# Will this change to a Trainium2 kernel pass its check?

The kernel runs 3 model parts in a row (tinystar, lstm, stablelm) on the 8 cores of one Trainium2 chip. It is written with Tile and Bass and kept as a source tree under src/, which a build step joins into one file. The check builds it, runs it in the instruction-level simulator with the race detector on, and compares the outputs with a reference. The source before the change passes.

## The change

~~~diff
--- a/src/duet.py
+++ b/src/duet.py
@@ -37,20 +37,20 @@
     def pieces(self):
         low, high = (0, 1), (2, 3)
         return (
-            (self.pump(2), self.second_drive, self.own_inputs(0), self.turn(2)),
-            (self.pump(2), self.by_step(2), self.by_step(3), self.own_inputs(1), self.drive(1, low), self.drive(1, high), self.turn(2)),
-            (self.pump(2), self.project(0), self.first_rows, self.turn(3)),
-            (self.pump(2), self.by_step(4), self.by_step(5), self.own_inputs(2), self.drive(2, low), self.drive(2, high), self.statistics, self.turn(1)),
-            (self.pump(2), self.turned, self.by_step(6), self.turn(3)),
-            (self.pump(2), self.by_step(7), self.own_inputs(3), self.drive(3, low), self.drive(3, high), self.turn(1)),
-            (self.pump(2), self.qkv(0), self.project(1), self.turn(2)),
-            (self.pump(2), self.qkv(1), self.project(2), self.turn(2)),
+            (self.pump(1), self.second_drive, self.own_inputs(0), self.turn(2)),
+            (self.pump(1), self.by_step(2), self.by_step(3), self.own_inputs(1), self.drive(1, low), self.drive(1, high), self.turn(2)),
+            (self.pump(1), self.by_step(4), self.project(0), self.first_rows, self.turn(3)),
+            (self.pump(1), self.by_step(5), self.own_inputs(2), self.drive(2, low), self.drive(2, high), self.statistics, self.turn(1)),
+            (self.pump(1), self.turned, self.by_step(6), self.turn(3)),
+            (self.pump(1), self.by_step(7), self.own_inputs(3), self.drive(3, low), self.drive(3, high), self.turn(1)),
+            (self.qkv(0), self.project(1), self.turn(2)),
+            (self.qkv(1), self.project(2), self.turn(2)),
         )
     def sends(self):
         ls, sl, gather = self.ls, self.sl, self.exchange.gather
         inputs = lambda n: lambda: start.send_inputs(ls, self.exchange, n)
         rows = lambda i: lambda: self.outputs.rows(self.exchange, ls, i)
-        return ((inputs(2), inputs(3)), (inputs(4), inputs(5)), (lambda: gather(sl.x[:], ls.first[:]), inputs(6)), (inputs(7),), (rows(0),), (),
+        return ((inputs(2), inputs(3)), (inputs(4),), (lambda: gather(sl.x[:], ls.first[:]), inputs(5)), (inputs(6),), (inputs(7),), (rows(0),),
                 (rows(1),), (rows(2),))
     def run(self, x, outputs):
         self.outputs = outputs
~~~

## Review

The diff alters pieces and sends in src/duet.py: pump drops from 2 to 1 in six steps and goes in the last two, by_step(4) moves one slot earlier, three input sends and rows(0) move one slot later. What do pump, by_step, turn, own_inputs and run do in that file, and how do pieces and sends pair up?

~~~text
$ cat -n src/duet.py | sed -n '1,80p'
1	from src.common import norm
2	from src.common.order import Section
3	from src.lstm import cell, project, start, steps
4	from src.stablelm import attend, heads, load, output
5	class Duet:
6	    def __init__(self, lanes, arena, c, ls, sl, keys, stream, exchange):
7	        self.lanes, self.arena, self.c, self.ls, self.sl, self.stream, self.exchange = lanes, arena, c, ls, sl, stream, exchange
8	        self.keys = keys
9	        self.own = [lanes.dma(f"own{i}") for i in range(5)]
10	    def turn(self, n):
11	        return lambda s: self.keys.turn(s, n)
12	    def pump(self, n):
13	        return lambda s: self.stream.pump(s, n)
14	    def drive(self, i, quarters, step=(0, 1)):
15	        return lambda s: cell.drive(s, self.arena, self.c, self.ls, i, quarters, step)
16	    def second_drive(self, s):
17	        s.pe.wait(s.dve, s.dve.n)
18	        self.drive(0, range(4), (1,))(s)
19	    def by_step(self, n):
20	        return lambda s: s.give(("inputs", n // 2), s.dve, cell.by_step(s, s.dve, self.ls, n // 2, n % 2))
21	    def own_inputs(self, i):
22	        def piece(s):
23	            s.sp.wait(s.dve, s.dve.n)
24	            project.own_columns(s, self.c, self.ls, i, self.own[i])
25	        return piece
26	    def project(self, i):
27	        return lambda s: project.pair(s, self.arena, self.c, self.ls, i, 7)
28	    def first_rows(self, s):
29	        project.first_rows(s, self.arena, self.c, self.ls, 6)
30	    def statistics(self, s):
31	        heads.statistics(s, self.sl)
32	        load.own_input(s, self.c, self.sl, self.own[4])
33	    def turned(self, s):
34	        heads.turned(s, self.arena, self.c, self.sl)
35	    def qkv(self, part):
36	        return lambda s: heads.project(s, self.arena, self.c, self.sl, part)
37	    def pieces(self):
38	        low, high = (0, 1), (2, 3)
39	        return (
40	            (self.pump(2), self.second_drive, self.own_inputs(0), self.turn(2)),
41	            (self.pump(2), self.by_step(2), self.by_step(3), self.own_inputs(1), self.drive(1, low), self.drive(1, high), self.turn(2)),
42	            (self.pump(2), self.project(0), self.first_rows, self.turn(3)),
43	            (self.pump(2), self.by_step(4), self.by_step(5), self.own_inputs(2), self.drive(2, low), self.drive(2, high), self.statistics, self.turn(1)),
44	            (self.pump(2), self.turned, self.by_step(6), self.turn(3)),
45	            (self.pump(2), self.by_step(7), self.own_inputs(3), self.drive(3, low), self.drive(3, high), self.turn(1)),
46	            (self.pump(2), self.qkv(0), self.project(1), self.turn(2)),
47	            (self.pump(2), self.qkv(1), self.project(2), self.turn(2)),
48	        )
49	    def sends(self):
50	        ls, sl, gather = self.ls, self.sl, self.exchange.gather
51	        inputs = lambda n: lambda: start.send_inputs(ls, self.exchange, n)
52	        rows = lambda i: lambda: self.outputs.rows(self.exchange, ls, i)
53	        return ((inputs(2), inputs(3)), (inputs(4), inputs(5)), (lambda: gather(sl.x[:], ls.first[:]), inputs(6)), (inputs(7),), (rows(0),), (),
54	                (rows(1),), (rows(2),))
55	    def run(self, x, outputs):
56	        self.outputs = outputs
57	        lanes, arena, c, ls, sl = self.lanes, self.arena, self.c, self.ls, self.sl
58	        start.turned(lanes, arena, c, ls, x, self.exchange)
59	        start.start_state(lanes, arena, c, ls)
60	        for n, (pieces, sends) in enumerate(zip(self.pieces(), self.sends())):
61	            steps.run(lanes, arena, c, ls, n, self.exchange, self.turn(3), pieces, sends)
62	            if n == 3:
63	                norm.power(lanes, c, sl, self.exchange.cc.last_trigger)
64	        outputs.tokens(self.exchange, ls)
65	        with Section(lanes, "last_rows") as s:
66	            queries = heads.rotate(s, self.sl)
67	            self.qkv(2)(s)
68	            self.keys.turn(s, 2)
69	            heads.spread(s, self.arena, self.c, self.sl, queries)
70	            self.stream.pump(s, len(self.stream.loads) - self.stream.sent)
71	            self.keys.turn(s, 32 - self.keys.next)
72	            self.project(3)(s)
73	        outputs.rows(self.exchange, ls, 3)
74	        outputs.store(0)
75	        with Section(lanes, "decode") as s:
76	            d = attend.Decode(s, arena, c, sl)
77	            d.prepare()
78	            for g in range(4):
79	                d.scores(g)
80	            for g in range(4):
~~~

The lines show pieces and sends zipped per step n into steps.run, with by_step giving the key ("inputs", n // 2) and drive coming from src/lstm/cell.py. The pair n // 2 = 2, by_step(4) and by_step(5), is now split over two steps. What do cell.by_step and cell.drive read, write and take?

~~~text
$ cat -n src/lstm/cell.py | sed -n '1,75p'
1	from src.common.types import P, Act, Alu
2	from src.lstm.config import CELL, FORGET, FT, IN, KT, OUT, PER, PITCH, SEQS
3	def gates_of(arena, i):
4	    return arena.bank(2 * (i % 2), 2)
5	def fold(s, p):
6	    both = p.w_in[:, 0:2, :]
7	    s.dve.mark(s.lanes.nc.vector.tensor_tensor(both, both, p.w_in[:, FT:KT, :], Alu.add))
8	    s.done(s.dve, p.w_in)
9	def by_step(s, lane, p, i, t):
10	    src = p.xt[2 * i + t]
11	    view = src[:].rearrange("p r (f b) -> p f b r", f=FT)
12	    do = {s.dve: s.lanes.nc.vector.tensor_copy, s.act: s.lanes.nc.scalar.copy, s.pool: s.lanes.nc.gpsimd.tensor_copy}[lane]
13	    n = lane.mark(do(p.xs[i][:, t].rearrange("p f (b r) -> p f b r", r=8), view))
14	    s.done(lane, p.xs[i], src)
15	    return n
16	def drive(s, arena, c, p, i, quarters, steps=(0, 1)):
17	    nc, gates = s.lanes.nc, gates_of(arena, i)
18	    s.claim(s.pe, ("inputs", i), ("gates", i % 2))
19	    for q in quarters:
20	        out = gates[:, q * PITCH + steps[0] * SEQS:q * PITCH + (steps[-1] + 1) * SEQS]
21	        for k in range(FT):
22	            nc.tensor.matmul(out, lhsT=p.w_in[:, k, q * P:(q + 1) * P], rhs=p.xs[i][:, steps[0]:steps[-1] + 1, k, :], start=i > 0 and q % 2 == 0 and k == 0, stop=False,
23	                             skip_group_check=True)
24	        last = nc.tensor.matmul(out, lhsT=p.b_in[:, q * P:(q + 1) * P], rhs=c.ones[:, 0:len(steps) * SEQS], start=False, stop=False,
25	                                skip_group_check=True)
26	    s.pe.mark(last)
27	    s.done(s.pe, p.w_in, p.b_in, p.xs[i], c.ones, arena.pairs[i % 2])
28	def back(s, arena, p, i, t, state):
29	    nc, gates = s.lanes.nc, gates_of(arena, i)
30	    for q in (IN, FORGET, OUT, CELL):
31	        at = q * PITCH + t * SEQS
32	        for k in range(KT):
33	            last = nc.tensor.matmul(gates[:, at:at + SEQS], lhsT=p.w_back[:, k, q * P:(q + 1) * P], rhs=state[:, k, :], start=i + t == 0 and q % 2 == 0 and k == 0,
34	                                    stop=k == KT - 1, skip_group_check=True)
35	            if q == IN and k == 0:
36	                first = s.pe.mark(last)
37	    s.done(s.pe, p.w_back, arena.pairs[i % 2])
38	    return first, s.pe.mark(last)
39	def advance(s, arena, p, i, t, ready):
40	    nc, gates = s.lanes.nc, gates_of(arena, i)
41	    view = gates.rearrange("p (q n) -> p q n", n=PITCH)[:, :, t * SEQS:(t + 1) * SEQS]
42	    old, new = p.cell[t], p.cell[1 - t]
43	    s.act.wait(s.pe, ready)
44	    sig = s.act.mark(nc.scalar.activation(p.gate[:, 0:3, :], view[:, 0:3, :], Act.Sigmoid))
45	    tan = s.act.mark(nc.scalar.activation(p.gate[:, CELL, :], view[:, CELL, :], Act.Tanh))
46	    s.give(("gates", i % 2), s.act, tan)
47	    s.hand(s.act, arena.pairs[i % 2])
48	    s.dve.wait(s.act, sig)
49	    s.dve.mark(nc.vector.tensor_tensor(p.prod[:, 1, :], p.gate[:, FORGET, :], old[:], Alu.mult))
50	    s.dve.wait(s.act, tan)
51	    s.dve.mark(nc.vector.tensor_tensor(p.prod[:, 0, :], p.gate[:, IN, :], p.gate[:, CELL, :], Alu.mult))
52	    s.dve.wait_self()
53	    n = s.dve.mark(nc.vector.tensor_tensor(new[:], p.prod[:, 0, :], p.prod[:, 1, :], Alu.add))
54	    s.act.wait(s.dve, n)
55	    n = s.act.mark(nc.scalar.activation(p.prod[:, 0, :], new[:], Act.Tanh))
56	    s.dve.wait(s.act, n)
57	    s.hand(s.act, p.gate, p.prod, new)
58	    s.dve.mark(nc.vector.tensor_tensor(p.send[t][:], p.gate[:, OUT, :], p.prod[:, 0, :], Alu.mult))
59	    s.hand(s.dve, p.send[t])
60	    s.hand(s.dve, p.gate, p.prod, *p.cell, skip=1)
~~~

by_step copies p.xt[2 * i + t] to p.xs[i] with done and no wait at lines 9 to 15, and drive claims ("inputs", i) and ("gates", i % 2) on pe at line 18. Section comes from src/common/order.py. Does a claim see a give from an earlier section, and do two gives add up or replace each other?

~~~text
$ cat -n src/common/order.py | sed -n '1,80p'
1	class Lane:
2	    def __init__(self, engine, sem):
3	        self.engine, self.sem, self.n, self.seen = engine, sem, 0, {}
4	    def mark(self, inst, by=1):
5	        inst.then_inc(self.sem, by)
6	        self.n += by
7	        return self.n
8	    def wait(self, other, n):
9	        if n > self.seen.get(other, 0):
10	            self.engine.wait_ge(other.sem, n)
11	            self.seen[other] = n
12	    def wait_self(self):
13	        self.wait(self, self.n)
14	class Lanes:
15	    def __init__(self, tc):
16	        nc = tc.nc
17	        self.tc, self.nc = tc, nc
18	        self.pe = Lane(nc.tensor, tc.alloc_semaphore("lane_pe"))
19	        self.act = Lane(nc.scalar, tc.alloc_semaphore("lane_act"))
20	        self.dve = Lane(nc.vector, tc.alloc_semaphore("lane_dve"))
21	        self.pool = Lane(nc.gpsimd, tc.alloc_semaphore("lane_pool"))
22	        self.sp = Lane(nc.sync, None)
23	        self.dmas = []
24	    def dma(self, name):
25	        lane = Lane(None, self.tc.alloc_semaphore(name))
26	        self.dmas.append(lane)
27	        return lane
28	class Section:
29	    def __init__(self, lanes, name):
30	        self.lanes, self.name, self.keys, self.credits, self.arrivals = lanes, name, {}, {}, {}
31	        self.ends, self.hands = {}, []
32	        self.pe, self.act, self.dve, self.pool, self.sp = lanes.pe, lanes.act, lanes.dve, lanes.pool, lanes.sp
33	    def _all(self):
34	        return [self.pe, self.act, self.dve, self.pool, self.sp, *self.lanes.dmas]
35	    def __enter__(self):
36	        for lane in self._all():
37	            lane.n, lane.seen = 0, {}
38	        self.guard = self.lanes.tc.tile_critical(name=self.name, done=self.keys)
39	        self.guard.__enter__()
40	        return self
41	    def done(self, lane, *tensors):
42	        self.ends.setdefault(lane, {}).update((t.name, t) for t in tensors)
43	    def hand(self, lane, *tensors, skip=0):
44	        self.hands.append((lane, lane.n + skip, tensors))
45	    def give(self, what, lane, n=None):
46	        self.credits.setdefault(what, []).append((lane, lane.n if n is None else n))
47	    def claim(self, lane, *what):
48	        for one in what:
49	            for other, n in self.credits.pop(one, ()):
50	                lane.wait(other, n)
51	    def arrived(self, lane, tensor):
52	        for dma, n in self.arrivals.get(tensor.name, ()):
53	            lane.wait(dma, n)
54	    def load(self, lane, out, in_, *tensors, engine=None, run=None):
55	        cap = {"max_dma_last_dim": run} if run else {}
56	        n = lane.mark((engine or self.lanes.nc.sync).dma_start(out=out, in_=in_, **cap), 16)
57	        if tensors:
58	            self.done(lane, *tensors)
59	        return n
60	    def __exit__(self, *args):
61	        if args[0] is None:
62	            for lane, n, tensors in self.hands:
63	                self.keys.setdefault((lane.sem, min(n, lane.n)), []).extend(t[:] for t in tensors)
64	            for lane in self._all():
65	                if lane.n:
66	                    self.keys.setdefault((lane.sem, lane.n), []).extend(t[:] for t in self.ends.get(lane, {}).values())
67	        return self.guard.__exit__(*args)
~~~

Section.credits starts empty at line 30 and gives append at line 46, so the two by_step gives add up only in one section; across sections the done map (line 38) stands in. steps.run is called from src/duet.py line 61. Does a step hold one section, and do sends fall before or after it?

~~~text
$ cat -n src/lstm/steps.py | sed -n '1,70p'
1	from src.common.order import Section
2	from src.lstm import cell
3	def run(lanes, arena, c, p, n, exchange, wait, pieces, after):
4	    i, t = divmod(n, 2)
5	    with Section(lanes, f"step{n}") as s:
6	        if n == 0:
7	            state = p.h0t
8	            first, ready = cell.back(s, arena, p, 0, 0, state)
9	            wait(s)
10	            ready, _ = (cell.by_step(s, s.dve, p, 0, k) for k in range(2))
11	            s.pe.wait(s.dve, ready)
12	            cell.drive(s, arena, c, p, 0, range(4), (0,))
13	            first = ready = s.pe.n
14	            s.done(s.pe, state)
15	        else:
16	            state = p.state[(n - 1) // 2]
17	            first, ready = cell.back(s, arena, p, i, t, state[:, (n - 1) % 2])
18	            s.hand(s.pe, state)
19	        cell.advance(s, arena, p, i, t, ready)
20	        s.sp.wait(s.pe, first)
21	        for piece in pieces:
22	            piece(s)
23	    exchange.gather(p.state[i][:, t], p.send[t][:])
24	    for piece in after:
25	        piece()
~~~

Each step is one Section, and sends follow its end, after the state gather at line 23, so by_step(4) and by_step(5) now read what went out right after the step before. Open hazards: missing stream loads for qkv or turn, reuse of xt or xs, gather order or counts. Where are stream, xt, xs, pump and arrivals set?

~~~text
$ grep -rnE 'pump|\.sent\b|\.loads\b|\bxt\b|\bxs\b|arrivals|arrived|send_inputs|class .*(Stream|Keys|Exchange)|def turn\b|def gather|last_trigger|Duet\(' src
src/duet.py:10:    def turn(self, n):
src/duet.py:12:    def pump(self, n):
src/duet.py:13:        return lambda s: self.stream.pump(s, n)
src/duet.py:40:            (self.pump(2), self.second_drive, self.own_inputs(0), self.turn(2)),
src/duet.py:41:            (self.pump(2), self.by_step(2), self.by_step(3), self.own_inputs(1), self.drive(1, low), self.drive(1, high), self.turn(2)),
src/duet.py:42:            (self.pump(2), self.project(0), self.first_rows, self.turn(3)),
src/duet.py:43:            (self.pump(2), self.by_step(4), self.by_step(5), self.own_inputs(2), self.drive(2, low), self.drive(2, high), self.statistics, self.turn(1)),
src/duet.py:44:            (self.pump(2), self.turned, self.by_step(6), self.turn(3)),
src/duet.py:45:            (self.pump(2), self.by_step(7), self.own_inputs(3), self.drive(3, low), self.drive(3, high), self.turn(1)),
src/duet.py:46:            (self.pump(2), self.qkv(0), self.project(1), self.turn(2)),
src/duet.py:47:            (self.pump(2), self.qkv(1), self.project(2), self.turn(2)),
src/duet.py:51:        inputs = lambda n: lambda: start.send_inputs(ls, self.exchange, n)
src/duet.py:63:                norm.power(lanes, c, sl, self.exchange.cc.last_trigger)
src/duet.py:70:            self.stream.pump(s, len(self.stream.loads) - self.stream.sent)
src/tinystar/start.py:39:        stream.pump(s, 2)
src/tinystar/ffn.py:13:            s.arrived(s.pe, weights[k // 6])
src/tinystar/ffn.py:50:        stream.pump(s, loads[0])
src/tinystar/ffn.py:64:        stream.pump(s, loads[1])
src/tinystar/attend.py:64:    def turn(self, g, j):
src/tinystar/attend.py:140:        stream.pump(s, loads)
src/schedule.py:19:    first, second = tinystar_load.loads(ins, ts, 0), tinystar_load.loads(ins, ts, 1)
src/schedule.py:27:    w_back, w_in, h0a, h0b, c0, *rest = lstm_load.loads(ins, c, ls)
src/schedule.py:41:    buffers = [*(t[:] for t in (*ts.kvall, *ls.xt, *ls.state, sl.x, *sl.mixall, sl.y2all)), *outputs.buffers()]
src/schedule.py:51:        Duet(lanes, arena, c, ls, sl, keys, stream, exchange).run(ts.x, outputs)
src/common/norm.py:19:def turn(s, c, bank, ps, tiles, ready):
src/common/stream.py:26:class Stream:
src/common/stream.py:30:        self.loads, self.sent = [], 0
src/common/stream.py:32:        self.loads += loads
src/common/stream.py:33:    def pump(self, s, n=1):
src/common/stream.py:34:        for load in self.loads[self.sent:self.sent + n]:
src/common/stream.py:35:            lane = self.rings[self.sent % RING]
src/common/stream.py:41:            s.arrivals.setdefault(load.tensor.name, []).append((lane, lane.n))
src/common/stream.py:42:            self.sent += 1
src/common/order.py:30:        self.lanes, self.name, self.keys, self.credits, self.arrivals = lanes, name, {}, {}, {}
src/common/order.py:51:    def arrived(self, lane, tensor):
src/common/order.py:52:        for dma, n in self.arrivals.get(tensor.name, ()):
src/common/exchange.py:2:class Exchange:
src/common/exchange.py:13:    def gather(self, every, mine, pattern="R p f -> S p R f"):
src/lstm/start.py:28:        send_inputs(p, exchange, n)
src/lstm/start.py:29:def send_inputs(p, exchange, n):
(54 lines in all)
~~~

The grep placed Stream in src/common/stream.py lines 26 to 42, its list in src/schedule.py lines 19 to 51, and a call of arrived in src/tinystar/ffn.py. It did not show where xt and xs are allocated. What loads does the stream carry, in what order, at what point does Duet start, and which names lie in the exchange buffers?

~~~text
$ cat -n src/schedule.py | sed -n '1,65p'
1	from src.common.arena import Arena
2	from src.common.consts import Consts
3	from src.common.exchange import Exchange
4	from src.common.order import Lanes, Section
5	from src.common.stream import Stream
6	from src.duet import Duet
7	from src.outputs import Outputs
8	from src.lstm import load as lstm_load
9	from src.lstm.config import STEPS
10	from src.lstm.plan import Plan as LstmPlan
11	from src.stablelm import load as stablelm_load
12	from src.stablelm.keys import Keys
13	from src.stablelm.plan import Plan as StablelmPlan
14	from src.tinystar import layers as tinystar
15	from src.tinystar import load as tinystar_load
16	from src.tinystar.plan import Plan as TinystarPlan
17	SENDS = 2 + STEPS + STEPS + 1 + 1 + STEPS // 2 + 2 + 1
18	def all_loads(ins, c, ts, ls, sl):
19	    first, second = tinystar_load.loads(ins, ts, 0), tinystar_load.loads(ins, ts, 1)
20	    halves = stablelm_load.cache(sl.keys, ins["stablelm_k_past"], 2)
21	    keys = [halves[i:i + 2] for i in range(0, len(halves), 2)]
22	    values = stablelm_load.cache(sl.values, ins["stablelm_v_past"], 2)
23	    w_q, w_k, w_v, w_o = stablelm_load.weights(ins, sl)
24	    slots = ts.slots.tensors
25	    for load in values[12:14]:
26	        load.over(sl.w[2])
27	    w_back, w_in, h0a, h0b, c0, *rest = lstm_load.loads(ins, c, ls)
28	    start = [c0.over(slots[6]), *rest, w_v.over(slots[6]), h0a.over(slots[0]), w_q.over(slots[0]), h0b.over(slots[1]), w_k.over(slots[1])]
29	    wkv, w_q1, w_o1 = second[:3]
30	    return [*first, wkv, *keys[0], w_q1, w_o1, *second[3:9], w_back, w_in, *keys[1], *keys[2], *keys[3], *second[9:], *keys[4], *start,
31	            *(half for pair in keys[5:] for half in pair), *values, w_o]
32	def run(tc, ins, outs):
33	    nc = tc.nc
34	    arena, lanes = Arena(nc), Lanes(tc)
35	    ts, ls, sl = TinystarPlan(arena), LstmPlan(arena), StablelmPlan(arena)
36	    outputs = Outputs(nc, outs)
37	    c = Consts(lanes, arena)
38	    stream = Stream(lanes)
39	    stream.add(all_loads(ins, c, ts, ls, sl))
40	    keys = Keys(lanes, arena, c, sl)
41	    buffers = [*(t[:] for t in (*ts.kvall, *ls.xt, *ls.state, sl.x, *sl.mixall, sl.y2all)), *outputs.buffers()]
42	    vectors = lanes.dma("sl_vectors")
43	    with Exchange(tc, SENDS, buffers) as exchange:
44	        def between():
45	            with Section(lanes, "sl_small") as s:
46	                stablelm_load.small(s, ins, sl, vectors)
47	        def before_last():
48	            with Section(lanes, "sl_columns") as s:
49	                stablelm_load.columns(s, arena, c, sl, 4)
50	        tinystar.run(lanes, arena, c, ts, stream, exchange, ins, between, before_last, keys)
51	        Duet(lanes, arena, c, ls, sl, keys, stream, exchange).run(ts.x, outputs)
52	    nc.sync.dma_start(out=outs[2][:, :], in_=sl.y2all[:].rearrange("b r n -> b (r n)"))
~~~

Stream.pump lives at src/common/stream.py lines 33 to 42, as the grep over src/ pointed out, and marks a ring lane per load. What does a pump wait for, on which engine does it issue, and what does RING reuse mean for fewer pumps per section?

~~~text
$ cat -n src/common/stream.py | sed -n '1,45p'
1	RING = 10
2	class Load:
3	    def __init__(self, tensor, *copies, run=None):
4	        self.tensor, self.copies, self.names, self.run = tensor, copies, [tensor.name], run
5	    def over(self, *tensors):
6	        self.names += [t.name for t in tensors]
7	        return self
8	class Slots:
9	    def __init__(self, tensors):
10	        self.tensors, self.put, self.got = tensors, 0, 0
11	    def free(self, s, *tensors):
12	        s.hand(s.pe, *tensors)
13	        for t in tensors:
14	            s.give(t.name, s.pe)
15	    def load(self, view):
16	        self.put += 1
17	        t = self.tensors[(self.put - 1) % len(self.tensors)]
18	        return Load(t, (t[:], view))
19	    def halves(self, low, high):
20	        load = self.load(low)
21	        half = load.tensor.shape[0] // 2
22	        return Load(load.tensor, (load.tensor[0:half], low), (load.tensor[half:], high))
23	    def take(self):
24	        self.got += 1
25	        return self.tensors[(self.got - 1) % len(self.tensors)]
26	class Stream:
27	    def __init__(self, lanes):
28	        self.lanes = lanes
29	        self.rings = [lanes.dma(f"ring{i}") for i in range(RING)]
30	        self.loads, self.sent = [], 0
31	    def add(self, loads):
32	        self.loads += loads
33	    def pump(self, s, n=1):
34	        for load in self.loads[self.sent:self.sent + n]:
35	            lane = self.rings[self.sent % RING]
36	            s.sp.wait(lane, lane.n)
37	            s.claim(s.sp, *load.names)
38	            for out, in_ in load.copies:
39	                s.load(lane, out, in_, run=load.run)
40	            s.hand(lane, load.tensor)
41	            s.arrivals.setdefault(load.tensor.name, []).append((lane, lane.n))
42	            self.sent += 1
~~~

Those lines show that pump claims each load's names on sp and issues the next loads in list order; in src/schedule.py keys[5:], values and w_o come last, values[12:14] over sl.w[2]. With fewer pumps a key may be turned before its load. Keys comes from src/stablelm/keys.py, imported at src/schedule.py line 12. Which tile does the nth turn read, and what is waited on?

~~~text
$ cat -n src/stablelm/keys.py | sed -n '1,60p'
1	from src.common.types import P
2	from src.stablelm.config import CHUNK
3	BLOCK = 4
4	class Keys:
5	    def __init__(self, lanes, arena, c, p):
6	        self.nc, self.arena, self.c, self.p = lanes.nc, arena, c, p
7	        self.next, self.section, self.copied = 0, None, {}
8	    def turn(self, s, n, lanes=None):
9	        if self.section is not s:
10	            self.section, self.copied = s, {}
11	        nc, lanes = self.nc, lanes or (s.dve, s.act)
12	        for q in range(self.next, self.next + n):
13	            at, ps = q * BLOCK % CHUNK, self.arena.bank16(4 + q % 2)
14	            tensor = self.p.keys[q * BLOCK // CHUNK]
15	            block = tensor[:, at:at + BLOCK, :].rearrange("p b n -> p (b n)")
16	            lane = lanes[q % len(lanes)]
17	            s.arrived(s.pe, tensor)
18	            s.claim(s.pe, 4 + q % 2)
19	            if q - 2 in self.copied:
20	                s.pe.wait(*self.copied[q - 2])
21	            for i in range(8):
22	                last = nc.tensor.transpose(ps[:, i * P:(i + 1) * P], block[:, i * P:(i + 1) * P], self.c.ident[:])
23	            k = s.pe.mark(last)
24	            lane.wait(s.pe, k)
25	            self.copied[q] = (lane, lane.mark((nc.scalar.copy if lane is s.act else nc.vector.tensor_copy)(block, ps)))
26	            s.give(4 + q % 2, *self.copied[q])
27	            s.done(s.pe, tensor, self.c.ident, self.arena.pairs[2])
28	            s.done(lane, tensor, self.arena.pairs[2])
29	        self.next += n
~~~

Turn q reads p.keys[q * BLOCK // CHUNK], with arrived only for loads of the same section, so a turn must follow its load in program order. The positions of stream.sent and keys.next at Duet's start decide this; src/schedule.py line 50 hands both to tinystar.run. What pumps and turns does src/tinystar/layers.py make there?

~~~text
$ cat -n src/tinystar/layers.py | sed -n '1,80p'
1	from src.tinystar import attend, ffn, project, start
2	from src.tinystar.config import E, LAYERS
3	def run(lanes, arena, c, p, stream, exchange, ins, between, before_last, keys):
4	    gap, vectors = start.run(lanes, arena, c, p, stream, ins)
5	    for l in range(LAYERS):
6	        project.run(lanes, arena, c, p, l, keys)
7	        exchange.gather(p.kvall[l][:], p.kv[:])
8	        if l == 0:
9	            start.later(lanes, arena, c, p, ins, gap, vectors)
10	        attend.run(lanes, arena, c, p, l, stream, (7, 14)[l])
11	        if l == 0:
12	            start.second_vectors(lanes, arena, c, p)
13	            lanes.nc.gpsimd.memset(p.qt[E:E + 1, :, :], 0.0)
14	            between()
15	        else:
16	            before_last()
17	        ffn.run(lanes, arena, c, p, l, keys, stream, ((1, 6), (1, 12))[l])
~~~

src/tinystar/layers.py shows pump arguments 7 and (1, 6) for layer 0, 14 and (1, 12) for layer 1, with src/tinystar/start.py line 39 adding 2: likely 43 loads before Duet. Turn counts did not show there. Where do turns happen before Duet, how many loads fill each list of all_loads, and where are xt and xs placed?

~~~text
$ grep -rnE 'slots\.(load|halves)|Load\(|CHUNK|keys\.turn|self\.(xt|xs|keys|values|w)\b.*=|def (loads|cache)|pump\(s, loads|load\.(halves|load)' src
src/duet.py:8:        self.keys = keys
src/duet.py:11:        return lambda s: self.keys.turn(s, n)
src/duet.py:68:            self.keys.turn(s, 2)
src/duet.py:71:            self.keys.turn(s, 32 - self.keys.next)
src/tinystar/ffn.py:50:        stream.pump(s, loads[0])
src/tinystar/ffn.py:64:        stream.pump(s, loads[1])
src/tinystar/attend.py:140:        stream.pump(s, loads)
src/tinystar/load.py:10:    return Load(p.wkv[l], (p.wkv[l][:, :, 0:E], view("tinystar_w_k")), (p.wkv[l][:, :, E:P], view("tinystar_w_v")))
src/tinystar/load.py:42:    loads = [p.slots.load(view("tinystar_w_q")), p.slots.halves(w_o[0], w_o[1])]
src/tinystar/load.py:43:    return loads + [p.slots.load(up[:, :, b * D:(b + 1) * D]) for b in range(4)] + [p.slots.load(down[b]) for b in range(4)]
src/tinystar/load.py:44:def loads(ins, p, l):
src/schedule.py:19:    first, second = tinystar_load.loads(ins, ts, 0), tinystar_load.loads(ins, ts, 1)
src/schedule.py:27:    w_back, w_in, h0a, h0b, c0, *rest = lstm_load.loads(ins, c, ls)
src/common/stream.py:18:        return Load(t, (t[:], view))
src/common/stream.py:22:        return Load(load.tensor, (load.tensor[0:half], low), (load.tensor[half:], high))
src/common/order.py:30:        self.lanes, self.name, self.keys, self.credits, self.arrivals = lanes, name, {}, {}, {}
src/lstm/plan.py:6:        self.xt = [early.take(f"ls_xt{n}", [P, 8, FT * PER], BF16) for n in range(STEPS)]
src/lstm/plan.py:10:        self.xs = [act.take(f"ls_xs{i}", [P, 2, FT, SEQS], BF16) for i in range(4)]
src/lstm/load.py:7:    return Load(w, *((w[:, :, q * P:(q + 1) * P], view[:, g, bass.ds(pid, 1), :, :].rearrange("p c k u -> p (c k) u")) for q, g in enumerate(GATES)))
src/lstm/load.py:10:def loads(ins, c, p):
src/lstm/load.py:12:    b_in = Load(p.b_in, *((p.b_in[:, q * P:(q + 1) * P], bias[:, g, bass.ds(c.pid, 1), :].rearrange("o c u -> o (c u)")) for q, g in enumerate(GATES)))
src/lstm/load.py:16:    h0 = [Load(t, (t[:], ins["lstm_h0"][:, i * HID // 2:(i + 1) * HID // 2])) for i, t in enumerate(p.h0)]
src/lstm/load.py:17:    return [gate_columns(c.pid, p.w_back, ins["lstm_w_back"]), gate_columns(c.pid, p.w_in, ins["lstm_w_in"]), *h0, Load(p.c0, (p.c0[:], c0)),
src/lstm/load.py:18:            Load(p.b_row, (p.b_row[:], b_row)), b_in, Load(p.w_own, (p.w_own[:], w_own))]
src/stablelm/config.py:7:CHUNK = 16
src/stablelm/plan.py:2:from src.stablelm.config import BATCH, CHUNK, GROUPS, HALF, HEADS, KT, OWN, PER, ROT, RUN
src/stablelm/plan.py:16:        self.w = [arena.region("ring", skip=skip * KB).take(f"sl_w{n}", [P, KT, OWN], BF16) for n, skip in (("q", 0), ("k", 9), ("v", 54))]
src/stablelm/plan.py:19:        self.keys = [keys.take(f"sl_k{i}", [P, CHUNK, RUN], BF16) for i in range(BATCH // CHUNK)]
src/stablelm/plan.py:20:        self.values = [arena.region(name, skip=skip).take(f"sl_v{i}", [P, CHUNK, RUN], BF16) for i, (name, skip) in enumerate(VALUES)]
src/stablelm/attend.py:2:from src.stablelm.config import CHUNK, E, GROUPS, HEADS, OWN, PER, SCALE
src/stablelm/attend.py:17:            keys = p.keys[b // CHUNK]
src/stablelm/attend.py:20:                last = nc.tensor.matmul(ps[:, at:at + 8], lhsT=keys[:, b % CHUNK, pair * P:(pair + 1) * P], rhs=p.qx[:, :, b],
src/stablelm/attend.py:78:            values, at = p.values[b // CHUNK], b % PER * 8
src/stablelm/attend.py:81:                last = nc.tensor.matmul(ps[:, at:at + 8], lhsT=values[:, b % CHUNK, pair * P:(pair + 1) * P], rhs=p.px[g][:, pair, :, b % PER],
src/stablelm/load.py:4:from src.stablelm.config import BATCH, CHUNK, E, GROUPS, KT, OWN, PER
src/stablelm/load.py:32:def cache(tensors, src, parts=1):
src/stablelm/load.py:33:    n = CHUNK // parts
src/stablelm/load.py:35:    return [Load(t, (t[:, k * n:(k + 1) * n, :], view(CHUNK * i + k * n)), run=512) for i, t in enumerate(tensors) for k in range(parts)]
src/stablelm/load.py:38:    return [Load(t, (t[:], view(name))) for t, name in zip((*p.w, p.w_o), "qkvo")]
src/stablelm/keys.py:2:from src.stablelm.config import CHUNK
(42 lines in all)
~~~

Ten loads per slot list (src/tinystar/load.py 42 to 43), two halves of 8 rows each per key tile, and BLOCK 4 make two turns per half. The lines showed no keys.turn under src/tinystar, yet keys is passed there; xt is in early, xs in act. Who turns before Duet, what does send_inputs send, and who else lies in early and act?

~~~text
$ grep -rnE '\.turn\(s|keys\.turn|turns\b|, keys[,)]|region\("(early|act)"|early\.take|act\.take|(early|act) ?= |gather\(p\.|exchange\.gather|return \[.*wkv|range\(LAYERS' src
src/duet.py:6:    def __init__(self, lanes, arena, c, ls, sl, keys, stream, exchange):
src/duet.py:11:        return lambda s: self.keys.turn(s, n)
src/duet.py:50:        ls, sl, gather = self.ls, self.sl, self.exchange.gather
src/duet.py:68:            self.keys.turn(s, 2)
src/duet.py:71:            self.keys.turn(s, 32 - self.keys.next)
src/duet.py:95:            self.exchange.gather(sl.mixall[half][:].rearrange("p r u b -> p r (u b)"), sl.mixt[half][:].rearrange("p u b -> p (u b)"))
src/duet.py:98:        self.exchange.gather(sl.y2all[:], sl.y2[:])
src/outputs.py:12:        exchange.gather(self.y0[:, :, :], ls.y0[:])
src/outputs.py:14:        exchange.gather(self.y1[i][:, :, :], ls.y1[i][:].rearrange("b t u -> b (t u)"))
src/tinystar/layers.py:3:def run(lanes, arena, c, p, stream, exchange, ins, between, before_last, keys):
src/tinystar/layers.py:5:    for l in range(LAYERS):
src/tinystar/layers.py:6:        project.run(lanes, arena, c, p, l, keys)
src/tinystar/layers.py:7:        exchange.gather(p.kvall[l][:], p.kv[:])
src/tinystar/layers.py:17:        ffn.run(lanes, arena, c, p, l, keys, stream, ((1, 6), (1, 12))[l])
src/tinystar/start.py:33:    gap = arena.region("act", skip=36 * 1024).take("gap", [P, 2 * P], F32)
src/tinystar/start.py:36:    tokens, vectors = lanes.dma("tokens"), [lanes.dma(f"vectors{l}") for l in range(LAYERS)]
src/tinystar/project.py:12:        n = norm.turn(s, c, 6 + h, ps, [p.xn[:, k::KT] for k in range(3 * h, 3 * h + 3)], ready)
src/tinystar/project.py:57:            cached.turn(s, 3, (s.act,))
src/tinystar/project.py:64:            cached.turn(s, 1)
src/tinystar/plan.py:6:        act = arena.region("act")
src/tinystar/plan.py:7:        self.x = [act.take(f"ts_x{h}", [P, D // 2], F32) for h in range(2)]
src/tinystar/plan.py:8:        self.kvall = [act.take("ts_kvall0", [P, 8, P], BF16)]
src/tinystar/plan.py:9:        self.wkv = [act.take("ts_wkv0", [P, KT, P], BF16)]
src/tinystar/plan.py:10:        act = arena.region("act", skip=12 * 1024)
src/tinystar/plan.py:11:        self.kvall.append(act.take("ts_kvall1", [P, 8, P], BF16))
src/tinystar/plan.py:12:        self.wkv.append(act.take("ts_wkv1", [P, KT, P], BF16))
src/tinystar/plan.py:13:        self.xn = act.take("ts_xn", [P, D], BF16)
src/tinystar/plan.py:14:        self.ht = act.take("ts_ht", [P, KT, P], BF16)
src/tinystar/plan.py:15:        self.qt = act.take("ts_qt", [P, GROUPS, 512], BF16)
src/tinystar/plan.py:16:        self.kt = act.take("ts_kt", [P, JT, P], BF16)
src/tinystar/plan.py:17:        self.kv = act.take("ts_kv", [P, P], BF16)
src/tinystar/plan.py:18:        self.vrow = act.take("ts_vrow", [P, JT, P], BF16)
src/tinystar/plan.py:19:        self.vt = act.take("ts_vt", [P, JT, E], BF16)
src/tinystar/plan.py:20:        self.st = act.take("ts_st", [P, 2, 6], F32)
src/tinystar/plan.py:21:        self.mv = act.take("ts_mv", [P, 2], F32)
src/tinystar/plan.py:22:        self.rstd = act.take("ts_rstd", [P, 1], F32)
src/tinystar/plan.py:23:        self.top = act.take("ts_top", [P, 12], BF16)
src/tinystar/plan.py:24:        self.pt = [act.take(f"ts_pt{i}", [P, 512], BF16) for i in range(4)]
src/tinystar/plan.py:25:        self.ones = act.take("ts_ones", [P, E], BF16)
src/tinystar/plan.py:26:        self.inv = act.take("ts_inv", [P, 4], F32)
(89 lines in all)
~~~

Turns before Duet appear only as cached.turn in src/tinystar/project.py lines 57 and 64 among the 40 printed; ffn's use, send_inputs' source and the LSTM side of act were cut off. Hazards remain, among them xs[2] written one step sooner and the source of delayed input sends. Which tiles do act and early hold for LSTM and StableLM, and what does send_inputs gather?

~~~text
$ grep -rnE '"ls_|gather\(p\.|(act|early)\.take\(f?"sl_|(act|early) ?= ?.*skip|region\("(act|early)"' src
src/tinystar/layers.py:7:        exchange.gather(p.kvall[l][:], p.kv[:])
src/tinystar/start.py:33:    gap = arena.region("act", skip=36 * 1024).take("gap", [P, 2 * P], F32)
src/tinystar/plan.py:6:        act = arena.region("act")
src/tinystar/plan.py:10:        act = arena.region("act", skip=12 * 1024)
src/tinystar/plan.py:33:        late = arena.region("act", skip=43904)
src/lstm/start.py:30:    exchange.gather(p.xt[n][:], p.xsend[:, n].rearrange("p f b -> p (f b)"))
src/lstm/plan.py:5:        early = arena.region("act", skip=3072)
src/lstm/plan.py:6:        self.xt = [early.take(f"ls_xt{n}", [P, 8, FT * PER], BF16) for n in range(STEPS)]
src/lstm/plan.py:7:        act = arena.region("act", skip=12 * 1024)
src/lstm/plan.py:8:        self.state = [act.take(f"ls_state{i}", [P, 2, KT, SEQS], BF16) for i in range(4)]
src/lstm/plan.py:9:        self.h0t = act.take("ls_h0t", [P, KT, SEQS], BF16)
src/lstm/plan.py:10:        self.xs = [act.take(f"ls_xs{i}", [P, 2, FT, SEQS], BF16) for i in range(4)]
src/lstm/plan.py:11:        self.xown = act.take("ls_xown", [P, STEPS, SEQS], BF16)
src/lstm/plan.py:12:        self.send = [act.take(f"ls_send{i}", [P, SEQS], BF16) for i in range(2)]
src/lstm/plan.py:13:        self.cell = [act.take(f"ls_cell{i}", [P, SEQS], F32) for i in range(2)]
src/lstm/plan.py:14:        self.gate = act.take("ls_gate", [P, 4, SEQS], F32)
src/lstm/plan.py:15:        self.prod = act.take("ls_prod", [P, 2, SEQS], F32)
src/lstm/plan.py:16:        self.xsend = act.take("ls_xsend", [P, STEPS, FT, PER], BF16)
src/lstm/plan.py:17:        self.yt = act.take("ls_yt", [P, 2, SEQS], BF16)
src/lstm/plan.py:18:        self.y1 = [act.take(f"ls_y1{i}", [SEQS, 2, P], BF16) for i in range(4)]
src/lstm/plan.py:19:        self.y0 = arena.region("act", skip=46080).take("y0", [P, FT * P], BF16)
src/lstm/plan.py:21:        self.w_own = const.take("ls_w_own", [P, KT, P], BF16)
src/lstm/plan.py:22:        self.b_in = const.take("ls_b_in", [1, 4 * P], BF16)
src/lstm/plan.py:23:        self.b_own = const.take("ls_b_own", [P, 1], F32)
src/lstm/plan.py:25:        self.w_in = raw.take("ls_w_in", [P, KT, 4 * P], BF16)
src/lstm/plan.py:26:        self.w_back = raw.take("ls_w_back", [P, KT, 4 * P], BF16)
src/lstm/plan.py:27:        self.h0 = [arena.region("ring", skip=(8 + 9 * i) * 1024).take(f"ls_h0{i}", [SEQS, HID // 2], BF16) for i in range(2)]
src/lstm/plan.py:29:        self.c0 = late.take("ls_c0", [SEQS, P], BF16)
src/lstm/plan.py:30:        self.b_row = late.take("ls_b_row", [1, P], BF16)
src/lstm/plan.py:31:        self.first = late.take("ls_first", [P, P], BF16)
src/lstm/steps.py:23:    exchange.gather(p.state[i][:, t], p.send[t][:])
src/stablelm/plan.py:21:        early = arena.region("act")
src/stablelm/plan.py:22:        self.x = early.take("sl_x", [P, 8, P], BF16)
src/stablelm/plan.py:23:        self.xown = early.take("sl_xown", [P, OWN], BF16)
src/stablelm/plan.py:24:        self.st = early.take("sl_st", [P, 2, 6], F32)
src/stablelm/plan.py:25:        self.mv = early.take("sl_mv", [P, 2], F32)
src/stablelm/plan.py:26:        self.rstd = early.take("sl_rstd", [P, 1], F32)
src/stablelm/plan.py:27:        self.stat = early.take("sl_stat", [P, 8, GROUPS], F32)
src/stablelm/plan.py:28:        early = arena.region("act", skip=3 * KB)
src/stablelm/plan.py:29:        self.qkv = early.take("sl_qkv", [P, 3 * OWN], F32)
(47 lines in all)
~~~

The grep answered for send_inputs: it gathers p.xsend[:, n] into p.xt[n] (src/lstm/start.py line 30). xt lies in act at 3072, where sl_qkv also starts at 3 KB; xs and xsend are taken in sequence from 12 KB. The list was cut at 40 of 47 lines, so later StableLM tiles over xsend stay open. Does the changed kernel pass?

## Verdict

1. The change pumps 6 loads in the steps instead of 16, moves by_step(4) to step 2, delays inputs(5), inputs(6), inputs(7) and rows(0) by one step.
2. Split pair: credits die with a Section (order.py 30), so drive(2) claims by_step(5) alone. by_step(4)'s write reaches Tile through done (cell.py 14, order.py 64-66), as xs[2] under DVE's final count of step 2. Closed as far as Tile honours that map.
3. Input order: sends follow the section (steps.py 23-25). inputs(4) to inputs(7) follow steps 1 to 4; by_step(4) to by_step(7) stand in steps 2 to 5. Each xt window lies inside its old one, so sl_qkv at 3 KB gains no new overlap.
4. Keys: likely 43 loads precede Duet and end at w_k, so six pumps load keys[5:]. Halves present after steps 0 to 5 likely number 11 to 16, two turns each. Duet turns 5, 2, 3, 1, 3, 1, 2, 2; with 2 in last_rows that is 21, and 32 blocks exist, so at most 11 come earlier. Of steps 0 to 5, steps 2 and 4 leave the fewest to spare: they need at most 21 of 26 and 25 of 30. Closed on the likely load count.
5. Values: last_rows pumps the remainder after qkv(2) (duet.py 67, 70); ring reuse waits on sp (stream.py 36), values[12:14] claim sl.w[2]. Line 70 covers the smaller count.
6. Open: xsend must survive until inputs(7) after step 4; the tile heads.turned writes was not read. Exchange internals were not read either. Overlap is judged unlikely. The kernel likely passes.

Forecast: passes.

## The check

~~~text
tile_stack_tinystar_lstm_stablelm.py: 33 modules, 1524 lines
Relative error of output 0 in the simulator: 4.693e-03
Relative error of output 1 in the simulator: 4.977e-03
Relative error of output 2 in the simulator: 6.113e-03
1 passed
~~~

## What the pass rests on

The run passed with relative errors of 4.693e-03, 4.977e-03 and 6.113e-03, so xsend and the Exchange stood the change. One order still to be looked at is by_step(4) in step 2 feeding drive(2) in step 3 with no shared credit; the done map of src/common/order.py lists that write. What does tile_critical do with tensors missing from done?

~~~text
$ grep -rnE 'def tile_critical|done=|done:|done\b.*(tensor|key|semaphore)' lib/concourse/tile.py
(nothing)
~~~

That grep gave no line for tile_critical in lib/concourse/tile.py, so the rule for done is still unread. Where in lib/concourse is tile_critical defined, and where does it treat the done map and a tensor that the map leaves out?

~~~text
$ grep -rnE 'tile_critical|\bdone\b' lib/concourse
(library or docs, not printed)
~~~

The grep pointed to lib/concourse/tile_rust.pyi, with the definition of tile_critical starting at line 849 and its done argument there. The question is what that text says of a tensor left out of done: whether later sections then wait longer, wait less, or the build refuses it.

~~~text
$ cat -n lib/concourse/tile_rust.pyi | sed -n '848,905p'
(library or docs, not printed)
~~~

The stub gave the signature of tile_critical and no rule for a tensor left out of done. Where in docs/ is the done argument described, with what it says of tensors that no key lists?

~~~text
$ grep -rnE '`?done`?(=| maps| lists| names|\b.*tile_critical)|tile_critical.*done' docs
(library or docs, not printed)
~~~

The grep pointed to docs/trainium-docs/programming-models/02-tile.md lines 135 to 160: a tile counts as finished when all its keys are reached, and a left-out written tensor draws the drains back with a warning. What does Tile wait for after a key listed on DVE for a written tile?

~~~text
$ cat -n docs/trainium-docs/programming-models/02-tile.md | sed -n '133,164p'
(library or docs, not printed)
~~~

The page showed that, with done=, Tile waits longer, not less, where code touches a tensor that the body writes and the map omits, and holds an instruction of the body back until what came before on its tensors is finished; ordering the body's instructions among themselves is left to the kernel. So by_step(4) is covered across steps 2 and 3, while by_step(5) and drive(2) share step 3. Without the credit for inputs 2, does drive(2) read too soon?

After the split, the give of ("inputs", 2) by by_step(5) is the credit that drive(2) claims on pe in step 3 (src/lstm/cell.py line 18). It makes PE wait for the DVE copy into xs[2][:, 1]. With done=, ordering these two instructions of one section is left to the kernel. Without the give, PE can run the drive(2) matmuls after the back matmuls of step 3, while DVE is still held in advance by ACT, so it should read the second half of ls_xs2 before that half is written.

~~~diff
--- a/src/duet.py
+++ b/src/duet.py
@@ -40,7 +40,7 @@
             (self.pump(1), self.second_drive, self.own_inputs(0), self.turn(2)),
             (self.pump(1), self.by_step(2), self.by_step(3), self.own_inputs(1), self.drive(1, low), self.drive(1, high), self.turn(2)),
             (self.pump(1), self.by_step(4), self.project(0), self.first_rows, self.turn(3)),
-            (self.pump(1), self.by_step(5), self.own_inputs(2), self.drive(2, low), self.drive(2, high), self.statistics, self.turn(1)),
+            (self.pump(1), lambda s: cell.by_step(s, s.dve, self.ls, 2, 1), self.own_inputs(2), self.drive(2, low), self.drive(2, high), self.statistics, self.turn(1)),
             (self.pump(1), self.turned, self.by_step(6), self.turn(3)),
             (self.pump(1), self.by_step(7), self.own_inputs(3), self.drive(3, low), self.drive(3, high), self.turn(1)),
             (self.qkv(0), self.project(1), self.turn(2)),
~~~

The build likely succeeds and the run likely fails with a bad read: a PE matmul in step 3 reads bytes of ls_xs2 not last written through it, reported as potentially conflicting or uninitialized.

~~~text
tile_stack_tinystar_lstm_stablelm.py: 33 modules, 1524 lines
E   concourse.bass_interp.WorkerFailure: Worker process crashed during simulation: 1 (exit code 1), 2 (exit code 1), 3 (exit code 1), 4 (exit code 1), 5 (exit code 1), 6 (exit code 1), 7 (exit code 1)
E   Worker 1 raised RuntimeError: Attempt to read data for sbuf tensor timed_kernel/ls_xs2_153 (id: 66) accessed memory that's potentially conflicting with
E     - timed_kernel/ts_diag_117 (debug: Some(OpDebugInfo(OpDebugInfoData { op_name: None, tensorizer_id: None, filename: Some("tile_stack_tinystar_lstm_stablelm.py"), lineno: Some(40), bass_funcname: Some("common_arena__Arena.place"), kernel_name: Some("test_tile_stack_tinystar_lstm_stablelm:timed_kernel"), 
E    [len(self.mem_ids) = 157]
E   caused by RuntimeError: in instruction I-2635: OpDebugInfo(OpDebugInfoData { op_name: None, tensorizer_id: None, filename: Some("tile_stack_tinystar_lstm_stablelm.py"), lineno: Some(273), bass_funcname: Some("lstm_cell__drive"), kernel_name: Some("test_tile_stack_tinystar_lstm_stablelm:timed_kernel"), 
E   (The other workers' errors are in this exception's `raised`, and on stderr.)
1 failed
~~~

## Why

In the changed src/duet.py, by_step(4) fills the first half of ls_xs2 in step 2 and by_step(5) the second in step 3, where drive(2) reads both. The give of ("inputs", 2) by by_step(5) and the claim in src/lstm/cell.py make PE wait for that DVE copy. The changed kernel passed; with only that give removed, drive failed reading ls_xs2, potentially conflicting with ts_diag. The message names no half. For the first half, Section lists ls_xs2 under DVE's final count of step 2, and by_step(4) also stands ahead of by_step(5) on DVE. The runs do not isolate what orders that half, nor do they try the delayed input sends or the fewer pumps alone.

In these runs, drive(2) held where it claimed the credit that by_step(5) gave in the same section, and failed where that give was missing.

Read before the verdict: src/duet.py:1-80, src/lstm/cell.py:1-75, src/common/order.py:1-80, src/lstm/steps.py:1-70, src/schedule.py:1-65, src/common/stream.py:1-45, src/stablelm/keys.py:1-60, src/tinystar/layers.py:1-80.
